# Will this change to a Trainium2 kernel pass its check?

The kernel runs 3 model parts in a row (swinl, vae, smol135) on the 8 cores of one Trainium2 chip. It is written with Tile and Bass and kept as a source tree under src/, which a build step joins into one file. The check builds it, runs it in the instruction-level simulator with the race detector on, and compares the outputs with a reference. The source before the change passes.

## The change

~~~diff
--- a/src/common/consts.py
+++ b/src/common/consts.py
@@ -46,13 +46,14 @@
 def clear(k):
     k.dve.memset(k.t["vecrows1"], 0.0).then_inc(k.sem("consts.clear"), 1)
 def turn(k, part, bank):
-    rows, first = ROWS[part], part * ROWS[0]
+    rows = ROWS[part]
     k.pe.wait_ge(k.sem("consts"), 2)
     k.pe.wait_ge(*landed(k, (L_EARLY, L_LATE)[part]))
-    out = k.bank16[bank][:, :rows]
-    k.pe.transpose(out, k.t[f"vecrows{part}"][:rows, :], k.t["ident"][:rows, :rows]).then_inc(k.sem("vecs"), 1)
+    k.pe.transpose(k.bank16[bank][:, :rows], k.t[f"vecrows{part}"][:rows, :], k.t["ident"][:rows, :rows]).then_inc(k.sem("vecs"), 1)
+def keep(k, part, bank):
+    rows, first = ROWS[part], part * ROWS[0]
     k.dve.wait_ge(k.sem("vecs"), 2 * part + 1)
-    k.dve.tensor_copy(k.t["vecs"][:, first : first + rows], out).then_inc(k.sem("vecs"), 1)
+    k.dve.tensor_copy(k.t["vecs"][:, first : first + rows], k.bank16[bank][:, :rows]).then_inc(k.sem("vecs"), 1)
 def residual_tiles(k):
     k.dve.wait_ge(k.sem("consts"), 2)
     for tile, n in ((k.t["swinl.addA"], 96), (k.t["swinl.addB"], 64)):
--- a/src/schedule.py
+++ b/src/schedule.py
@@ -27,8 +27,8 @@
 def swinl(k):
     consts.make(k)
     consts.turn(k, 0, 7)
+    qkv.prepare(k)
     ln1.run(k)
-    qkv.prepare(k)
     hand.prepare(k)
     prep.constants(k)
     consts.residual_tiles(k)
@@ -37,6 +37,7 @@
     mixx.send(k, "attn.mixed")
     hand.pads(k)
     consts.turn(k, 1, 5)
+    consts.keep(k, 1, 5)
     wo.run(k)
     ln2.statistics(k)
     query.turn_weights(k)
--- a/src/smol135/plan.py
+++ b/src/smol135/plan.py
@@ -15,7 +15,7 @@
         ("smol.w_dn", [2, 576], BF, "conv2", "sffn"),
     ),
     *stack(
-        191424,
+        191808,
         ("smol.mixrows", [576], BF, "start", "sgather"),
         ("smol.parts", [576], F32, "start", "end"),
     ),
--- a/src/swinl/attn.py
+++ b/src/swinl/attn.py
@@ -24,20 +24,22 @@
         k.pe.wait_ge(k.sem("qkv.dve"), (4, 5, 6)[g])
         k.pe.wait_ge(k.sem("qkv.act"), (2, 4, 6)[g])
     pe.warm(k, k.bank[c.B_S[i % RING_S]][:, c.WIN :])
-    first = 288 - 32 * b
-    k.pe.matmul(out, t["flip"], t["swinl.bias"][:, g, first : first + c.WIN], start=True, stop=False)
-    k.pe.matmul(out, t["swinl.qbd"][:, g, b], t["swinl.kT"][:, g], start=False, stop=True).then_inc(k.sem("attn.scores"), 1)
+    bias, first = t["swinl.bias"][:, g], 288 - 32 * b
+    if i % 2:
+        k.pe.matmul(out[:, :64], t["flip"], bias[:, first + 256 : first + 320], start=True, stop=False, skip_group_check=True)
+        k.pe.matmul(out[:, 64:], t["flip"], bias[:, first : first + 256], start=False, stop=False, skip_group_check=True)
+    else:
+        k.pe.matmul(out, t["flip"], bias[:, first : first + 320], start=True, stop=False, skip_group_check=True)
+    keys = t["swinl.kT"][:, g, :320] if i % 2 else t["swinl.kT"][:, g, 64:]
+    k.pe.matmul(out, t["swinl.qbd"][:, g, b], keys, start=False, stop=True, skip_group_check=True).then_inc(k.sem("attn.scores"), 1)
 def turn(k, q):
-    bank, p = k.bank16[c.B_PT[q % RING_T]], k.t["swinl.p"]
+    bank, p = k.bank16[c.B_PT[q % RING_T]], k.t["swinl.p"].rearrange("p (q two) r -> p q (two r)", two=2)
     if q >= RING_T:
         k.pe.wait_ge(k.sem("attn.copy_act" if (q - RING_T) % 5 in ON_ACT else "attn.copy_dve"), copies(q - RING_T, (q - RING_T) % 5 in ON_ACT))
-    for odd in (0, 1):
-        i = 2 * q + odd
-        k.pe.wait_ge(k.sem("attn.scaled"), i + 1)
-        tile = p[:, i % RING_P]
-        for chunk in (0, 1):
-            k.pe.transpose(bank[:, 256 * chunk + 128 * odd : 256 * chunk + 128 * (odd + 1)], tile[:, 128 * chunk : 128 * (chunk + 1)], k.t["ident"])
-        last = k.pe.transpose(bank[64 * odd : 64 * odd + 64, 512:640], tile[:, 256:320], k.t["ident"])
+    k.pe.wait_ge(k.sem("attn.scaled"), 2 * q + 2)
+    for piece in range(5):
+        cols = slice(128 * piece, 128 * (piece + 1))
+        last = k.pe.transpose(bank[:, cols], p[:, q % (RING_P // 2), cols], k.t["ident"])
     last.then_inc(k.sem("attn.turned"), 1)
 def mix(k, g):
     v, pT, bank = k.t["swinl.v"], k.t["swinl.pT"][:, g % 2], k.bank[c.B_MIX[g % 2]]
@@ -56,13 +58,13 @@
             out = bank[32 * j : 32 * j + 32, : c.WIN]
             if step in (0, 2):
                 chunk = step // 2
-                rhs = pT[:, :, 256 * chunk : 256 * (chunk + 1)].rearrange("p q (o h u) -> p q o h u", o=2, h=4)[:, :, :, j]
+                rhs = pT.rearrange("p q (x u) -> p q x u", u=32)[:, :, 4 * chunk + j : 4 * chunk + j + 13 : 12]
                 lhsT = v[:, chunk, head]
                 out = out.rearrange("p (q o u) -> p q o u", q=5, o=2)
             else:
                 odd = step // 2
                 rows = slice(64 * odd, 64 * odd + 64)
-                rhs = pT[rows, :, 512 + 32 * j : 544 + 32 * j]
+                rhs = pT[rows, :, 256 + 32 * j : 288 + 32 * j]
                 lhsT = v[rows, 2, head]
                 out = out.rearrange("p (q o u) -> p q o u", q=5, o=2)[:, :, odd]
             last = k.pe.matmul(out, lhsT, rhs, start=step == 0, stop=step == 3)
@@ -80,6 +82,8 @@
             scores(k, s)
         if s >= LAG and (s - LAG) % 2 and (s - LAG) // 2 < PAIRS:
             q = (s - LAG) // 2
+            if s > c.TILES:
+                pe.warm(k, k.bank[c.B_S[0]], 2)
             turn(k, q)
             if q % 5 == 0 and q:
                 mix(k, q // 5 - 1)
--- a/src/swinl/ln1.py
+++ b/src/swinl/ln1.py
@@ -1,4 +1,4 @@
-from src.common import norms
+from src.common import consts, norms, pe
 from src.common.consts import vec
 from src.common.dt import ACT, ALU
 from src.common.stream import landed
@@ -24,12 +24,14 @@
         k.pool.wait_ge(stats, 3 * (i + 1))
         norms.rstd(k, rs[:n, i, 0:1], mv[:n, i, 1:2], t["mhalf"][:n, 0:1], c.EPS, power, 2 * (i + 1))
     for i, n in enumerate(c.ROWS):
+        pe.warm(k, k.bank[c.B_Q], 4 if i == 0 else 2)
         k.pe.wait_ge(normed, i + 1)
         for kt in range(c.KT):
             out = k.bank16[kt][:, 128 * i : 128 * i + n]
             last = k.pe.transpose(out, xn[:n, i, 128 * kt : 128 * (kt + 1)], t["ident"][:n, :n])
             if i == 2:
                 last.then_inc(turned, 1)
+    consts.keep(k, 0, c.B_K)
     k.dve.wait_ge(k.sem("vecs"), 2)
     for kt in range(c.KT):
         src, gain, bias = k.bank16[kt][:, : c.WIN], vec(k, "swinl_g_a", kt), vec(k, "swinl_b_a", kt)
--- a/src/swinl/plan.py
+++ b/src/swinl/plan.py
@@ -16,7 +16,7 @@
         ("swinl.xn", [3, 768], BF, "ln1", "qkv"),
         ("swinl.hT", [6, 320], BF, "ln1", "attn"),
         ("swinl.qbd", [3, 10, 128], BF, "start", "attn"),
-        ("swinl.kT", [3, 320], BF, "qkv", "attn"),
+        ("swinl.kT", [3, 384], BF, "qkv", "attn"),
         ("swinl.v", [3, 384], BF, "qkv", "attn"),
         ("swinl.bias", [3, 608], BF, "start", "attn"),
         ("swinl.p", [6, 320], BF, "attn", "attn"),
@@ -31,7 +31,7 @@
         ("swinl.y0", [2, 768], BF, "down", "end"),
     ),
     *stack(
-        166592,
+        166976,
         ("swinl.mixT", [3, 320], BF, "attn", "wo"),
         ("swinl.mixall", [6, 160], BF, "start", "wo"),
         ("swinl.xr", [2, 768], BF, "start", "wo"),
--- a/src/swinl/qkv.py
+++ b/src/swinl/qkv.py
@@ -39,15 +39,16 @@
     last.then_inc(k.sem("qkv.act" if engine is k.act else "qkv.dve"), 1)
 def k_evacuate(k, g, at):
     k.act.wait_ge(k.sem("qkv.pe"), at)
-    out, src = k.t["swinl.kT"][:, g], k.bank[c.B_K][:, : c.WIN]
-    k.act.activation(out, src, ACT.Identity, bias=vec(k, "swinl_b_k", g)).then_inc(k.sem("qkv.act"), 1)
+    kT, src = k.t["swinl.kT"][:, g], k.bank[c.B_K][:, : c.WIN]
+    k.act.activation(kT[:, 64:], src, ACT.Identity, bias=vec(k, "swinl_b_k", g))
+    k.act.activation(kT[:, :64], src[:, 256:], ACT.Identity, bias=vec(k, "swinl_b_k", g)).then_inc(k.sem("qkv.act"), 1)
 def v_evacuate(k):
     k.dve.wait_ge(*landed(k, c.L_BV))
     for i in range(3):
         k.dve.wait_ge(k.sem("qkv.pe"), 3 + i)
         k.dve.tensor_tensor(k.t["swinl.v"][:, i], k.bank[c.B_V[i]][:, : c.HALF], k.t["swinl.bv"], ALU.add).then_inc(k.sem("qkv.dve"), 1)
 def prepare(k):
-    k.pool.memset(k.t["swinl.qbd"], 0.0).then_inc(k.sem("qkv.clear"), 1)
+    k.dve.memset(k.t["swinl.qbd"], 0.0).then_inc(k.sem("qkv.clear"), 1)
 def first(k):
     pe_ = k.pe
     for kt in range(c.KT):
--- a/src/vae/plan.py
+++ b/src/vae/plan.py
@@ -11,7 +11,7 @@
         ("vae.w_kT", [4, 512], BF, "start", "query"),
     ),
     *stack(
-        173504,
+        173888,
         ("vae.x2T", [8, 384], BF, "start", "vattn"),
         ("vae.x2rows", [8, 512], BF, "start", "vattn"),
         ("vae.all1", [8, 32], F32, "start", "gn1"),
~~~

## Review

The change moves vecs copies, reorders qkv.prepare, widens swinl.kT and rewrites the score layout. Which files does src/ hold, so that the places of semaphores and engine orders can be found?

~~~text
$ wc -l src/*
    1 src/NAME
  206 src/build.py
   30 src/common/arena.py
    5 src/common/banks.py
   60 src/common/consts.py
   13 src/common/ctx.py
    9 src/common/dt.py
   31 src/common/exchange.py
   38 src/common/groupnorm.py
    8 src/common/layout.py
   10 src/common/norms.py
    9 src/common/pe.py
    5 src/common/stages.py
   13 src/common/stream.py
   16 src/main.py
  124 src/schedule.py
   15 src/smol135/config.py
  118 src/smol135/ffn.py
   27 src/smol135/loads.py
   37 src/smol135/mix.py
   69 src/smol135/plan.py
   62 src/smol135/prep.py
   88 src/smol135/qkv.py
   51 src/smol135/scores.py
  141 src/swinl/attn.py
   22 src/swinl/config.py
   29 src/swinl/down.py
   42 src/swinl/ln1.py
   44 src/swinl/ln2.py
   44 src/swinl/loads.py
   31 src/swinl/mixx.py
   13 src/swinl/out.py
   67 src/swinl/plan.py
   67 src/swinl/qkv.py
   23 src/swinl/up.py
   30 src/swinl/wo.py
   64 src/vae/attend.py
   21 src/vae/config.py
   80 src/vae/conv.py
   47 src/vae/hand.py
   20 src/vae/loads.py
   54 src/vae/plan.py
   88 src/vae/query.py
   63 src/vae/vout.py
 2035 total
~~~

The listing showed 2035 lines, with src/swinl/attn.py at 141 lines as the main changed file. How do scores, turn, mix and the pipeline loop in src/swinl/attn.py wait on and signal each other before the change?

~~~text
$ cat -n src/swinl/attn.py | sed -n '1,80p'
1	from src.common import pe
2	from src.common.dt import ACT, ALU, AX
3	from src.common.stream import landed
4	from src.swinl import config as c
5	from src.swinl import qkv
6	LAG = 4
7	RING_S, RING_P, RING_T = 3, 6, 3
8	PAIRS = c.TILES // 2
9	ON_ACT = (1, 3)
10	LATER = {2: ("q", 1), 4: ("k", 1), 6: ("q", 2), 8: ("k", 2)}
11	def copies(q, on_act):
12	    mine = [p for p in range(5) if (p in ON_ACT) == on_act]
13	    return len(mine) * (q // 5) + sum(p <= q % 5 for p in mine)
14	def run(k):
15	    pe_program(k)
16	    dve_program(k)
17	    act_program(k)
18	def scores(k, i):
19	    g, b = divmod(i, c.BLOCKS)
20	    t, out = k.t, k.bank[c.B_S[i % RING_S]][:, : c.WIN]
21	    if i >= RING_S:
22	        k.pe.wait_ge(k.sem("attn.exp"), i - RING_S + 1)
23	    if b == 0:
24	        k.pe.wait_ge(k.sem("qkv.dve"), (4, 5, 6)[g])
25	        k.pe.wait_ge(k.sem("qkv.act"), (2, 4, 6)[g])
26	    pe.warm(k, k.bank[c.B_S[i % RING_S]][:, c.WIN :])
27	    first = 288 - 32 * b
28	    k.pe.matmul(out, t["flip"], t["swinl.bias"][:, g, first : first + c.WIN], start=True, stop=False)
29	    k.pe.matmul(out, t["swinl.qbd"][:, g, b], t["swinl.kT"][:, g], start=False, stop=True).then_inc(k.sem("attn.scores"), 1)
30	def turn(k, q):
31	    bank, p = k.bank16[c.B_PT[q % RING_T]], k.t["swinl.p"]
32	    if q >= RING_T:
33	        k.pe.wait_ge(k.sem("attn.copy_act" if (q - RING_T) % 5 in ON_ACT else "attn.copy_dve"), copies(q - RING_T, (q - RING_T) % 5 in ON_ACT))
34	    for odd in (0, 1):
35	        i = 2 * q + odd
36	        k.pe.wait_ge(k.sem("attn.scaled"), i + 1)
37	        tile = p[:, i % RING_P]
38	        for chunk in (0, 1):
39	            k.pe.transpose(bank[:, 256 * chunk + 128 * odd : 256 * chunk + 128 * (odd + 1)], tile[:, 128 * chunk : 128 * (chunk + 1)], k.t["ident"])
40	        last = k.pe.transpose(bank[64 * odd : 64 * odd + 64, 512:640], tile[:, 256:320], k.t["ident"])
41	    last.then_inc(k.sem("attn.turned"), 1)
42	def mix(k, g):
43	    v, pT, bank = k.t["swinl.v"], k.t["swinl.pT"][:, g % 2], k.bank[c.B_MIX[g % 2]]
44	    k.pe.wait_ge(k.sem("attn.copy_act"), copies(5 * g + 4, True))
45	    k.pe.wait_ge(k.sem("attn.copy_dve"), copies(5 * g + 4, False))
46	    if g == 0:
47	        k.pe.wait_ge(k.sem("qkv.act"), 6)
48	        k.pe.wait_ge(k.sem("qkv.dve"), 6)
49	    if g == 2:
50	        k.pe.wait_ge(k.sem("attn.mixed"), 1)
51	    for step in range(4):
52	        if step == 3:
53	            k.pe.wait_ge(k.sem("attn.half"), g + 1)
54	        for j in range(4):
55	            head = slice(128 * g + 32 * j, 128 * g + 32 * j + 32)
56	            out = bank[32 * j : 32 * j + 32, : c.WIN]
57	            if step in (0, 2):
58	                chunk = step // 2
59	                rhs = pT[:, :, 256 * chunk : 256 * (chunk + 1)].rearrange("p q (o h u) -> p q o h u", o=2, h=4)[:, :, :, j]
60	                lhsT = v[:, chunk, head]
61	                out = out.rearrange("p (q o u) -> p q o u", q=5, o=2)
62	            else:
63	                odd = step // 2
64	                rows = slice(64 * odd, 64 * odd + 64)
65	                rhs = pT[rows, :, 512 + 32 * j : 544 + 32 * j]
66	                lhsT = v[rows, 2, head]
67	                out = out.rearrange("p (q o u) -> p q o u", q=5, o=2)[:, :, odd]
68	            last = k.pe.matmul(out, lhsT, rhs, start=step == 0, stop=step == 3)
69	        if step == 1:
70	            last.then_inc(k.sem("attn.half"), 1)
71	    last.then_inc(k.sem("attn.mix"), 1)
72	def pe_program(k):
73	    k.pe.wait_ge(k.sem("consts"), 3)
74	    k.pe.wait_ge(*landed(k, c.L_BIAS))
75	    for s in range(c.TILES + LAG + 2):
76	        if s in LATER:
77	            kind, g = LATER[s]
78	            (qkv.q_matmuls if kind == "q" else qkv.k_matmuls)(k, g)
79	        if s < c.TILES:
80	            scores(k, s)
~~~

The listing showed that src/swinl/attn.py runs to line 141. What do the last lines of src/swinl/attn.py do on the other engines: the softmax, the copies into swinl.pT and the reads of swinl.p?

~~~text
$ cat -n src/swinl/attn.py | sed -n '80,141p'
80	            scores(k, s)
81	        if s >= LAG and (s - LAG) % 2 and (s - LAG) // 2 < PAIRS:
82	            q = (s - LAG) // 2
83	            turn(k, q)
84	            if q % 5 == 0 and q:
85	                mix(k, q // 5 - 1)
86	    mix(k, 2)
87	def dve_program(k):
88	    nmx, total, rin = k.t["swinl.nmx"], k.t["swinl.sum"], k.t["swinl.rin"]
89	    for s in range(c.TILES + LAG + 4):
90	        if s < c.TILES:
91	            k.dve.wait_ge(k.sem("attn.scores"), s + 1)
92	            k.dve.tensor_reduce(nmx[:, s : s + 1], k.bank[c.B_S[s % RING_S]][:, : c.WIN], AX.X, ALU.max, negate=True).then_inc(k.sem("attn.max"), 1)
93	        if s in LATER and LATER[s][0] == "q":
94	            qkv.q_evacuate(k, LATER[s][1], k.dve, 4 + 2 * LATER[s][1])
95	        if s % 2 == 0 and 2 <= s <= c.TILES:
96	            q = s // 2 - 1
97	            k.dve.wait_ge(k.sem("attn.exp"), 2 * q + 2)
98	            k.dve.reciprocal(rin[:, 2 * q : 2 * q + 2], total[:, 2 * q : 2 * q + 2]).then_inc(k.sem("attn.rin"), 1)
99	        if s % 2 and 3 <= s <= c.TILES + 1:
100	            q = (s - 3) // 2
101	            k.dve.wait_ge(k.sem("attn.rin"), q + 1)
102	            for i in (2 * q, 2 * q + 1):
103	                tile = k.t["swinl.p"][:, i % RING_P]
104	                k.dve.tensor_scalar(tile, tile, rin[:, i : i + 1], None, ALU.mult).then_inc(k.sem("attn.scaled"), 1)
105	        q = (s - LAG - 2) // 2
106	        if s % 2 == 0 and 0 <= q < PAIRS and q % 5 not in ON_ACT:
107	            copy(k, q, k.dve)
108	def copy(k, q, engine):
109	    engine.wait_ge(k.sem("attn.turned"), q + 1)
110	    if q >= 10:
111	        engine.wait_ge(k.sem("attn.mix"), 1)
112	    out, in_ = k.t["swinl.pT"][:, q // 5 % 2, q % 5], k.bank16[c.B_PT[q % RING_T]][:, :640]
113	    if engine is k.act:
114	        k.act.copy(out, in_).then_inc(k.sem("attn.copy_act"), 1)
115	    else:
116	        k.dve.tensor_copy(out, in_).then_inc(k.sem("attn.copy_dve"), 1)
117	def act_program(k):
118	    p, nmx, total = k.t["swinl.p"], k.t["swinl.nmx"], k.t["swinl.sum"]
119	    for s in range(c.TILES + LAG + 4):
120	        if s < c.TILES:
121	            k.act.wait_ge(k.sem("attn.max"), s + 1)
122	            if s >= RING_P:
123	                k.act.wait_ge(k.sem("attn.turned"), (s - RING_P) // 2 + 1)
124	            k.act.activation(
125	                p[:, s % RING_P], k.bank[c.B_S[s % RING_S]][:, : c.WIN], ACT.Exp, bias=nmx[:, s : s + 1], accum_out=total[:, s : s + 1],
126	            ).then_inc(k.sem("attn.exp"), 1)
127	        if s in LATER:
128	            kind, g = LATER[s]
129	            if kind == "q":
130	                qkv.q_evacuate(k, g, k.act, 4 + 2 * g)
131	            else:
132	                qkv.k_evacuate(k, g, 5 + 2 * g)
133	        q = (s - LAG - 2) // 2
134	        if s % 2 == 0 and 0 <= q < PAIRS and q % 5 in ON_ACT:
135	            copy(k, q, k.act)
136	        if s % 2 == 0 and q in (6, 11):
137	            mix_copy(k, q // 5 - 1)
138	    mix_copy(k, 2)
139	def mix_copy(k, g):
140	    k.act.wait_ge(k.sem("attn.mix"), g + 1)
141	    k.act.copy(k.t["swinl.mixT"][:, g], k.bank[c.B_MIX[g % 2]][:, : c.WIN]).then_inc(k.sem("attn.mixed"), 1)
~~~

The listing showed src/swinl/qkv.py at 67 lines. Who fills swinl.qbd, swinl.kT and swinl.v in that file, on which engines, and which waits stand before the fill of swinl.qbd?

~~~text
$ cat -n src/swinl/qkv.py | sed -n '1,67p'
1	from src.common import pe
2	from src.common.consts import vec
3	from src.common.dt import ACT, ALU
4	from src.common.stream import landed
5	from src.swinl import config as c
6	def q_matmuls(k, g):
7	    if g:
8	        k.pe.wait_ge(k.sem("qkv.dve"), (0, 1, 5)[g])
9	        k.pe.wait_ge(k.sem("qkv.act"), (0, 1, 3)[g])
10	    out = k.bank[c.B_Q][:, : c.WIN]
11	    w, hT = k.t["swinl.w_q"], k.t["swinl.hT"]
12	    pe.group(k, out, [(w[:, kt, 128 * g : 128 * (g + 1)], hT[:, kt]) for kt in range(c.KT)]).then_inc(k.sem("qkv.pe"), 1)
13	def k_matmuls(k, g):
14	    if g:
15	        k.pe.wait_ge(k.sem("qkv.act"), 2 * g)
16	    out = k.bank[c.B_K][:, : c.WIN]
17	    w, hT = k.t["swinl.w_k"], k.t["swinl.hT"]
18	    pe.group(k, out, [(w[:, kt, 128 * g : 128 * (g + 1)], hT[:, kt]) for kt in range(c.KT)]).then_inc(k.sem("qkv.pe"), 1)
19	def v_matmuls(k):
20	    w, hT = k.t["swinl.w_v"], k.t["swinl.hT"]
21	    k.pe.wait_ge(*landed(k, c.L_V))
22	    for i, n in enumerate(c.ROWS):
23	        rows = slice(128 * i, 128 * i + n)
24	        for half in range(128 // n):
25	            out = k.bank[c.B_V[i]][n * half : n * (half + 1), : c.HALF]
26	            last = pe.group(k, out, [(hT[:, kt, rows], w[:, kt]) for kt in range(c.KT)])
27	        last.then_inc(k.sem("qkv.pe"), 1)
28	def q_evacuate(k, g, engine, at):
29	    engine.wait_ge(k.sem("qkv.pe"), at)
30	    src, dst = k.bank[c.B_Q], k.t["swinl.qbd"]
31	    for j in ((0, 1) if engine is k.act else (2, 3)):
32	        rows = slice(32 * j, 32 * j + 32)
33	        out = dst[rows, g, :, rows]
34	        in_ = src[rows, : c.WIN].rearrange("p (b t) -> p b t", t=32)
35	        if engine is k.act:
36	            last = k.act.activation(out, in_, ACT.Identity, bias=k.t["swinl.bqs"][rows, g : g + 1], scale=c.SCALE)
37	        else:
38	            last = k.dve.tensor_scalar(out, in_, vec(k, "swinl_b_q", g)[rows], c.SCALE, ALU.add, ALU.mult)
39	    last.then_inc(k.sem("qkv.act" if engine is k.act else "qkv.dve"), 1)
40	def k_evacuate(k, g, at):
41	    k.act.wait_ge(k.sem("qkv.pe"), at)
42	    out, src = k.t["swinl.kT"][:, g], k.bank[c.B_K][:, : c.WIN]
43	    k.act.activation(out, src, ACT.Identity, bias=vec(k, "swinl_b_k", g)).then_inc(k.sem("qkv.act"), 1)
44	def v_evacuate(k):
45	    k.dve.wait_ge(*landed(k, c.L_BV))
46	    for i in range(3):
47	        k.dve.wait_ge(k.sem("qkv.pe"), 3 + i)
48	        k.dve.tensor_tensor(k.t["swinl.v"][:, i], k.bank[c.B_V[i]][:, : c.HALF], k.t["swinl.bv"], ALU.add).then_inc(k.sem("qkv.dve"), 1)
49	def prepare(k):
50	    k.pool.memset(k.t["swinl.qbd"], 0.0).then_inc(k.sem("qkv.clear"), 1)
51	def first(k):
52	    pe_ = k.pe
53	    for kt in range(c.KT):
54	        pe_.wait_ge(k.sem("ln1.dve" if kt % 2 else "ln1.act"), kt // 2 + 1)
55	    pe_.wait_ge(*landed(k, c.L_Q))
56	    q_matmuls(k, 0)
57	    pe_.wait_ge(*landed(k, c.L_K))
58	    k_matmuls(k, 0)
59	    v_matmuls(k)
60	    k.dve.tensor_scalar(k.t["swinl.bqs"], vec(k, "swinl_b_q", 0, 3), c.SCALE, None, ALU.mult).then_inc(k.sem("qkv.bqs"), 1)
61	    k.dve.wait_ge(k.sem("qkv.clear"), 1)
62	    k.act.wait_ge(k.sem("qkv.clear"), 1)
63	    k.act.wait_ge(k.sem("qkv.bqs"), 1)
64	    q_evacuate(k, 0, k.act, 1)
65	    k_evacuate(k, 0, 2)
66	    q_evacuate(k, 0, k.dve, 1)
67	    v_evacuate(k)
~~~

The listing showed src/swinl/ln1.py at 42 lines. Which banks, engines and semaphores does layer norm 1 use around the place where the change puts the vecs copy and the warm calls?

~~~text
$ cat -n src/swinl/ln1.py | sed -n '1,42p'
1	from src.common import norms
2	from src.common.consts import vec
3	from src.common.dt import ACT, ALU
4	from src.common.stream import landed
5	from src.swinl import config as c
6	def run(k):
7	    t = k.t
8	    xw, xn, hT, st, mv, rs = (t[f"swinl.{n}"] for n in ("xw", "xn", "hT", "st", "mv", "rs"))
9	    stats, power, normed = k.sem("ln1.stats"), k.sem("ln1.power"), k.sem("ln1.normed")
10	    turned, on_act, on_dve = k.sem("ln1.turned"), k.sem("ln1.act"), k.sem("ln1.dve")
11	    def dve_normalize(i):
12	        n = c.ROWS[i]
13	        k.dve.wait_ge(power, 2 * (i + 1))
14	        norms.normalize(k, xn[:n, i], xw[:n, i], mv[:n, i, 0:1], rs[:n, i, 0:1]).then_inc(normed, 1)
15	    for i, n in enumerate(c.ROWS):
16	        k.dve.wait_ge(*landed(k, c.L_X[i]))
17	        norms.row_stats(k, st[:n, i], mv[:n, i], [xw[:n, i, 0:384], xw[:n, i, 384:768]], stats)
18	        k.dve.wait_ge(stats, 3 * i + 2)
19	        k.dve.bn_aggr(mv[:n, i], st[:n, i]).then_inc(stats, 1)
20	        if i:
21	            dve_normalize(i - 1)
22	    dve_normalize(2)
23	    for i, n in enumerate(c.ROWS):
24	        k.pool.wait_ge(stats, 3 * (i + 1))
25	        norms.rstd(k, rs[:n, i, 0:1], mv[:n, i, 1:2], t["mhalf"][:n, 0:1], c.EPS, power, 2 * (i + 1))
26	    for i, n in enumerate(c.ROWS):
27	        k.pe.wait_ge(normed, i + 1)
28	        for kt in range(c.KT):
29	            out = k.bank16[kt][:, 128 * i : 128 * i + n]
30	            last = k.pe.transpose(out, xn[:n, i, 128 * kt : 128 * (kt + 1)], t["ident"][:n, :n])
31	            if i == 2:
32	                last.then_inc(turned, 1)
33	    k.dve.wait_ge(k.sem("vecs"), 2)
34	    for kt in range(c.KT):
35	        src, gain, bias = k.bank16[kt][:, : c.WIN], vec(k, "swinl_g_a", kt), vec(k, "swinl_b_a", kt)
36	        if kt % 2 == 0:
37	            k.act.wait_ge(k.sem("vecs"), 2)
38	            k.act.wait_ge(turned, kt + 1)
39	            k.act.activation(hT[:, kt], src, ACT.Identity, bias=bias, scale=gain).then_inc(on_act, 1)
40	        else:
41	            k.dve.wait_ge(turned, kt + 1)
42	            k.dve.tensor_scalar(hT[:, kt], src, gain, bias, ALU.mult, ALU.add).then_inc(on_dve, 1)
~~~

The listing showed src/swinl/config.py at 22 lines. Which bank numbers do B_K, B_Q, B_S, B_PT, B_MIX and B_V have?

~~~text
$ cat -n src/swinl/config.py | sed -n '1,22p'
1	WIN, DIM, HID = 320, 768, 3072
2	KT = DIM // 128
3	HALF = DIM // 2
4	GROUPS, BLOCKS = 3, 10
5	TILES = GROUPS * BLOCKS
6	SCALE, EPS = 0.176776695, 1e-5
7	PART = (96, 64)
8	COLS = (0, 96, 160)
9	HT = HID // 128
10	ROWS = (128, 128, 64)
11	SPAN = 608
12	L_X = ((0, 16), (1, 16), (2, 16))
13	L_Q, L_K, L_V, L_BIAS, L_XR, L_O = (3, 16), (4, 16), (5, 16), (6, 48), (7, 64), (8, 16)
14	L_UP, L_DOWN = ((9, 16), (10, 16), (11, 16)), ((12, 16), (13, 16))
15	L_BV, L_ROWS = (15, 16), (15, 48)
16	B_Q, B_K, B_V = 6, 7, (0, 1, 2)
17	B_S, B_PT, B_MIX = (0, 1, 2), (3, 4, 5), (6, 7)
18	B_WO = ((0, 1), (2, 3))
19	B_LN2 = ((4, 5), (6, 7))
20	B_UP = (0, 1, 2, 3)
21	B_DOWN = ((4, 5), (6, 7))
22	CUTS = ((0, 512), (512, 768))
~~~

The listing showed src/common/consts.py at 60 lines. What do ROWS, turn and the other functions of src/common/consts.py do with the vecs semaphore and the consts semaphore?

~~~text
$ cat -n src/common/consts.py | sed -n '1,60p'
1	from src.common.dt import ALU, BF
2	from src.common.stream import landed, ring
3	EARLY = [("swinl_g_a", 6), ("swinl_b_a", 6), ("swinl_b_q", 3), ("swinl_b_k", 3)]
4	LATE = [
5	    ("swinl_g_m", 6), ("swinl_b_m", 6), ("swinl_b_up", 24), ("vae_g_r1", 4), ("vae_b_r1", 4), ("vae_b_c1c", 4), ("vae_time", 4),
6	    ("vae_g_r2", 4), ("vae_b_r2", 4), ("vae_b_c2c", 4), ("vae_g_at", 4), ("vae_b_at", 4), ("vae_b_q", 4), ("vae_b_v", 4),
7	    ("smol135_g_a", 5), ("smol135_g_m", 5), ("smol135_cos", 1), ("smol135_sin", 1),
8	]
9	L_EARLY = (14, 16 * len(EARLY))
10	L_LATE = (14, L_EARLY[1] + 16 * (len(LATE) + 2))
11	ROWS = [sum(n for _, n in part) for part in (EARLY, LATE)]
12	COLUMN, at_ = {}, 0
13	for name_, n_ in EARLY + LATE:
14	    COLUMN[name_], at_ = at_, at_ + n_
15	def vec(k, name, i=0, n=1):
16	    return k.t["vecs"][:, COLUMN[name] + i : COLUMN[name] + i + n]
17	def loads(k, part):
18	    tag, rows, out, row = (L_EARLY, L_LATE)[part], k.t[f"vecrows{part}"], [], 0
19	    wait = [(ring(k, L_EARLY[0]), L_EARLY[1])] if part else []
20	    for name, n in (EARLY, LATE)[part]:
21	        src = k.ins[name]
22	        flat = src[:, :].rearrange("o c -> (o c)") if len(src.shape) == 2 else src[:]
23	        size = flat.shape[0]
24	        if size == 32:
25	            out.append((tag, rows[row : row + 1, :].rearrange("o (q c) -> o q c", q=4), flat.rearrange("(o q c) -> o q c", o=1, q=1).to_broadcast([1, 4, 32])))
26	        else:
27	            full = size // 128
28	            out.append((tag, rows[row : row + full, :], flat[: 128 * full].rearrange("(r c) -> r c", c=128), *wait))
29	            if full < n:
30	                out.append((tag, rows[row + full : row + n, : size - 128 * full], flat[128 * full :].rearrange("(r c) -> r c", r=1)))
31	        row, wait = row + n, []
32	    return out
33	def make(k):
34	    t, pool, done = k.t, k.pool, k.sem("consts")
35	    steps = k.sem("consts.steps")
36	    pool.memset(t["ident"], 0.0).then_inc(steps, 1)
37	    pool.memset(t["flip"], 0.0).then_inc(steps, 1)
38	    pool.memset(t["ones"], 1.0)
39	    pool.memset(t["warm"], 0.0)
40	    pool.memset(t["mhalf"], -0.5).then_inc(done, 1)
41	    pool.wait_ge(steps, 1)
42	    pool.affine_select(t["ident"], t["ident"], [[-1, 128]], ALU.not_equal, 1.0, base=0, channel_multiplier=1).then_inc(done, 1)
43	    pool.wait_ge(steps, 2)
44	    flip = t["flip"].rearrange("p (j u) -> p j u", j=4)
45	    pool.affine_select(flip, flip, [[-32, 4], [1, 32]], ALU.not_equal, 1.0, base=-31, channel_multiplier=1).then_inc(done, 1)
46	def clear(k):
47	    k.dve.memset(k.t["vecrows1"], 0.0).then_inc(k.sem("consts.clear"), 1)
48	def turn(k, part, bank):
49	    rows, first = ROWS[part], part * ROWS[0]
50	    k.pe.wait_ge(k.sem("consts"), 2)
51	    k.pe.wait_ge(*landed(k, (L_EARLY, L_LATE)[part]))
52	    out = k.bank16[bank][:, :rows]
53	    k.pe.transpose(out, k.t[f"vecrows{part}"][:rows, :], k.t["ident"][:rows, :rows]).then_inc(k.sem("vecs"), 1)
54	    k.dve.wait_ge(k.sem("vecs"), 2 * part + 1)
55	    k.dve.tensor_copy(k.t["vecs"][:, first : first + rows], out).then_inc(k.sem("vecs"), 1)
56	def residual_tiles(k):
57	    k.dve.wait_ge(k.sem("consts"), 2)
58	    for tile, n in ((k.t["swinl.addA"], 96), (k.t["swinl.addB"], 64)):
59	        k.dve.tensor_copy(tile[:n], k.t["ident"][:n, :n])
60	        k.dve.memset(tile[n : n + 1], 1.0).then_inc(k.sem("consts.add"), 1)
~~~

src/swinl/config.py gave B_Q 6, B_K 7, B_S (0, 1, 2). Open hazards: warm on B_S[0] at s=31 before turn(13) waits, against the exp of tile 27; split start flags in odd scores; bank 7 until keep; vecs counts. Which columns and flags does pe.warm write?

~~~text
$ cat -n src/common/pe.py | sed -n '1,9p'
1	def group(k, out, pairs, start=True, stop=True):
2	    last = None
3	    for i, (lhsT, rhs) in enumerate(pairs):
4	        last = k.pe.matmul(out, lhsT, rhs, start=start and i == 0, stop=stop and i == len(pairs) - 1)
5	    return last
6	def warm(k, out, times=1):
7	    n = out.shape[1]
8	    for _ in range(times):
9	        k.pe.matmul(out, k.t["ident"], k.t["warm"][:, :n], start=True, stop=True, skip_group_check=True)
~~~

pe.warm writes all columns of its out with start=True and no wait; warm on k.bank[0] at s=31 is open against the exp of tile 27, as PE's last known exp count there is 27. For the start-flag hazard, where do the docs describe start, accumulation and the zero region in PSUM?

~~~text
$ grep -rnE 'zero.region|pending|skip_group_check|start=|start flag' docs
(library or docs, not printed)
~~~

The bank names B_S and B_PT are numbers. What shape and dtype does src/common/banks.py give k.bank and k.bank16, and do they share the same bytes?

~~~text
$ cat -n src/common/banks.py | sed -n '1,5p'
1	from src.common.dt import BF, F32
2	BANKS = 8
3	def place(nc):
4	    wide = [nc.alloc_psum_tensor(f"bank{b}", [128, 512], F32) for b in range(BANKS)]
5	    return [w[:] for w in wide], [w.bitcast(BF)[:] for w in wide]
~~~

k.bank[0] is [128, 512] F32, so warm writes all 320 score columns. What does src/swinl/wo.py wait for after attention, and does a wait on attn.exp stand there only after the warm at s=31 on PE?

~~~text
$ cat -n src/swinl/wo.py | sed -n '1,30p'
1	from src.common import pe
2	from src.common.stream import landed
3	from src.swinl import config as c
4	from src.swinl.mixx import COUNT
5	def run(k):
6	    t = k.t
7	    mixall, w, xr = t["swinl.mixall"], t["swinl.w_o"], t["swinl.xr"]
8	    def out(part, half):
9	        lo, hi = c.CUTS[half]
10	        return k.bank[c.B_WO[part][half]][: c.PART[part], : hi - lo]
11	    def heads(part, half, g):
12	        lo, hi = c.CUTS[half]
13	        cols = slice(c.COLS[part], c.COLS[part + 1])
14	        return [(mixall[:, 3 * hh + g, cols], w[:, 3 * hh + g, lo:hi]) for hh in (0, 1)]
15	    k.pe.wait_ge(*landed(k, c.L_XR))
16	    k.pe.wait_ge(k.sem("consts.add"), 2)
17	    k.pe.wait_ge(*landed(k, c.L_O))
18	    k.pe.wait_ge(k.sem("attn.exp"), c.TILES)
19	    k.pe.wait_ge(k.sem("attn.copy_dve"), 9)
20	    for part, add in enumerate((t["swinl.addA"], t["swinl.addB"])):
21	        n = c.PART[part]
22	        for half, (lo, hi) in enumerate(c.CUTS):
23	            pe.group(k, out(part, half), [(add[: n + 1], xr[: n + 1, part, lo:hi])], stop=False)
24	    for g in range(c.GROUPS):
25	        k.pe.wait_ge(k.sem(f"mixx.in{g}"), COUNT)
26	        for part in (0, 1):
27	            for half in (0, 1):
28	                last = pe.group(k, out(part, half), heads(part, half, g), start=False, stop=g == 2)
29	                if g == 2:
30	                    last.then_inc(k.sem("wo.pe"), 1)
~~~

wo.py:18 waits for exp 30 only after the warm. The start-flag hazard is still open; the earlier grep in the docs pointed to memories/02-psum.md, lines 105 to 173. Does the start=False bias matmul on columns 64 to 319 overwrite or add after start=True on columns 0 to 63?

~~~text
$ cat -n docs/trainium-docs/memories/02-psum.md | sed -n '105,173p'
(library or docs, not printed)
~~~

The PSUM page showed that one start=True clears the flags of the whole bank on the 32-partition quadrants that its matmul writes, and that start=False overwrites where the flag is clear and adds where it is set, so the split odd scores, on 128 partitions, likely hold. What does the check report for the warm on bank 0 at s=31?

## Verdict

1. Key order: odd tiles hold keys 256-319 first (kT and bias agree), so the five transposes give pieces even 0, even 1, both tails, odd 0, odd 1; mix reads the 32-column blocks j and 12+j, 4+j and 16+j, and the tails from column 256. This is consistent.
2. Start flags: the first bias matmul of an odd tile, start=True on 128 partitions, clears the bank's bits, so the second one, on columns whose bits are then clear, overwrites. Closed.
3. vecs: keep(0) precedes the DVE wait for 2 in ln1; ln1.dve orders k_matmuls(0) on bank 7 after it. qkv.clear still precedes both evacuations. Closed.
4. Warm in attn: at s=31 PE writes all 512 columns of bank 0 before turn(13) waits. The last user of bank 0 is tile 27 (27 % 3 = 0). PE has waited for attn.exp 29-3+1 = 27 in scores(29), which proves tiles 0 to 26, and for attn.scaled 2*12+2 = 26 in turn(12). DVE reaches scaled 26 at its s=27, after the max of tile 27 but with a wait for exp 26 only. The exp of tile 27 on ACT, the 28th, still reads bank 0 and nothing orders it. Before, scores waited for attn.exp ahead of its warm from tile 3 on, and wo.py:18 waits for exp 30 too late.
5. Weighs most: step 4, an unordered PE write and ACT read of one PSUM bank, a data race.

Forecast: data race.

## The check

~~~text
tile_stack_swinl_vae_smol135.py: 42 modules, 1881 lines
E   concourse.bass_interp.WorkerRaceCondition: Worker process crashed during simulation: 1 (exit code 1), 2 (exit code 1), 3 (exit code 1), 4 (exit code 1), 5 (exit code 1), 6 (exit code 1), 7 (exit code 1), 8 (exit code 1)
E   Worker 1 raised bass_rust.PsumBankConflict: PSUM bank conflict (core 0): PE WRITE(bank0) and the earlier Activation READ(bank0) both use PSUM bank 0, partitions 0-31, and nothing orders them: the earlier instruction is Activation instruction #53 and engine PE is only synchronized with Activation instructions through #52. Two engines may not access one 2048-byte PSUM bank within the same 32-partition quadrant at the same time, reads included and whether or not their bytes overlap (here partitions 0-127 on Activation and 0-127 on PE): the bank is one single-ported RAM per partition and the hardware does not arbitrate. On trn2 the NEFF runs to completion and NRT reports TRAINIUM_NC_ERROR_TYPE_PSUM_COLLISION (NRT_EXEC_COMPLETED_WITH_ERR, code 1004), a colliding read can return corrupted data and a colliding Activation or DVE write is mostly dropped; measured for every pairing of a PE write, an Activation read or write and a DVE read or write in one block, clean across quadrants and across banks. Order the two with a semaphore wait, or put them on different banks. (neuron-cc's schedul
E   Prior Instruction I-4743 : ACT Activation wait:S[attn_turned]>=11 out=[dt.bfloat16@timed_kernel/swinl_p_107_set+960:[[1920, 128], [1, 320]], dt.float32@timed_kernel/swinl_sum_123_set+27:[[30, 128], [1, 1]]] in=[dt.float32@bank0_set:[[512, 128], [1, 320]], dt.float32@timed_kernel/swinl_nmx_122_set+27:[[30, 128], [1, 1]], 1, 0] func=ActivationFunctionType.Exp  update:S[attn_exp]++1 layer=timed_kernel
E   Current Instruction I-4444 :  PE Matmult out=[dt.float32@bank0_set:[[512, 128], [1, 512]]] in=[dt.bfloat16@timed_kernel/warm_138_set:[[512, 128], [1, 512]], dt.bfloat16@timed_kernel/ident_129_set:[[128, 128], [1, 128]]] start_tensor_calc=True stop_tensor_calc=True tile_size=(128, 128) tile_position=(0, 0)  layer=timed_kernel
E   Prior READ AP: PhysicalAccessPattern(ap=[[512, 128], [1, 320]], offset=0, dtype=dt.float32, dynamic_ap_info=None, memref='bank0', memsetref='bank0_set', shape_register=None, bass_ap=None)
E   Current WRITE AP: PhysicalAccessPattern(ap=[[512, 128], [1, 512]], offset=0, dtype=dt.float32, dynamic_ap_info=None, memref='bank0', memsetref='bank0_set', shape_register=None, bass_ap=None)
E   Prior Instruction Traceback:
E     File "test_sim_stack_swinl_vae_smol135.py", line 1161, in test_tile_stack_swinl_vae_smol135
E       _rtest()
E     File "test_sim_stack_swinl_vae_smol135.py", line 867, in test_tile_stack_swinl_vae_smol135
E       _ret = tile_stack_swinl_vae_smol135_kernel(tc, ins, outs)
E     File "src/main.py:16, in tile_stack_swinl_vae_smol135_kernel
E       schedule__run(tc, ins, outs)
E     File "src/schedule.py:117, in schedule__run
E       schedule__swinl(k)
E     File "src/schedule.py:36, in schedule__swinl
E       swinl_attn__run(k)
E     File "src/swinl/attn.py:17, in swinl_attn__run
E       swinl_attn__act_program(k)
E     File "src/swinl/attn.py:128, in swinl_attn__act_program
E       k.act.activation(
E   Current Instruction Traceback:
E     File "test_sim_stack_swinl_vae_smol135.py", line 1161, in test_tile_stack_swinl_vae_smol135
E       _rtest()
E     File "test_sim_stack_swinl_vae_smol135.py", line 867, in test_tile_stack_swinl_vae_smol135
E       _ret = tile_stack_swinl_vae_smol135_kernel(tc, ins, outs)
E     File "src/main.py:16, in tile_stack_swinl_vae_smol135_kernel
E       schedule__run(tc, ins, outs)
E     File "src/schedule.py:117, in schedule__run
E       schedule__swinl(k)
E     File "src/schedule.py:36, in schedule__swinl
E       swinl_attn__run(k)
E     File "src/swinl/attn.py:15, in swinl_attn__run
E       swinl_attn__pe_program(k)
E     File "src/swinl/attn.py:86, in swinl_attn__pe_program
E       common_pe__warm(k, k.bank[swinl_config__B_S[0]], 2)
E     File "src/common/pe.py:9, in common_pe__warm
E       k.pe.matmul(out, k.t["ident"], k.t["warm"][:, :n], start=True, stop=True, skip_group_check=True)
E   (The other workers' errors are in this exception's `raised`, and on stderr.)
1 failed
~~~

## Finding the cause

The check reported a PSUM bank conflict: the PE write from pe.warm (src/swinl/attn.py:86) on bank 0 against the ACT exp read, with PE synchronized one instruction too early. Does the check pass once PE waits for attn.exp 28 ahead of this warm?

The message is PsumBankConflict on bank 0: the PE matmul of pe.warm at src/swinl/attn.py:86 writes [128, 512], while the exp with accum_out at swinl.sum column 27 reads 320 columns. It is Activation instruction 53, and PE knows ACT only through 52. At s=31 the changed loop issues warm before turn(13) and its wait for attn.scaled 28. PE has waited so far for attn.exp 29-3+1 = 27 in scores(29), tiles 0 to 26, and attn.scaled 2*12+2 = 26 in turn(12), which on DVE follows a wait for exp 26. Tile 27 lies in bank 27 % 3 = 0, and its exp is the 28th increment. The added lines "if s > c.TILES" and pe.warm set it off, as scores waits for exp before its own warm from tile 3 on.

~~~diff
--- a/src/swinl/attn.py
+++ b/src/swinl/attn.py
@@ -83,6 +83,7 @@
         if s >= LAG and (s - LAG) % 2 and (s - LAG) // 2 < PAIRS:
             q = (s - LAG) // 2
             if s > c.TILES:
+                k.pe.wait_ge(k.sem("attn.exp"), c.TILES - 2)
                 pe.warm(k, k.bank[c.B_S[0]], 2)
             turn(k, q)
             if q % 5 == 0 and q:
~~~

The check likely passes: attn.exp 30-2 = 28 means that the exp of tile 27, the last reader of bank 0 in the scores, has ended. That exp waits on ACT for attn.turned 11, which turn(10) gives at s=25, ahead of this wait, so no cycle is likely.

~~~text
tile_stack_swinl_vae_smol135.py: 42 modules, 1882 lines
Relative error of output 0 in the simulator: 4.070e-03
Relative error of output 1 in the simulator: 4.718e-03
Relative error of output 2 in the simulator: 5.830e-03
1 passed
~~~

## Why

In the changed src/swinl/attn.py, pe.warm at line 86 writes all 512 columns of bank 0 at s=31, before turn(13) waits. The exp of tile 27 on ACT reads that bank (27 % 3 = 0). PE had waited for attn.exp 27, in scores(29), and attn.scaled 26, in turn(12); neither proves that the 28th exp had finished. The check raised PsumBankConflict: PE was synchronized through Activation instruction 52, and the read was 53. Adding only a PE wait for attn.exp 28 before this warm made the check pass, which bears out the mechanism.

Warming a score bank failed while the exp of the last tile in that bank was unproven, and held once PE had waited for attn.exp to count it, as PE does before the warm in scores from tile 3 on in every version.

Read before the verdict: src/swinl/attn.py:1-80, src/swinl/attn.py:80-141, src/swinl/qkv.py:1-67, src/swinl/ln1.py:1-42, src/swinl/config.py:1-22, src/common/consts.py:1-60, src/common/pe.py:1-9, src/common/banks.py:1-5, src/swinl/wo.py:1-30, docs/trainium-docs/memories/02-psum.md:105-173.
